# Will this change to a Trainium2 kernel pass its check?

The kernel runs 3 model parts in a row (bertb, ebf, cerebras) on the 8 cores of one Trainium2 chip. It is written with Tile and Bass and kept as a source tree under src/, which a build step joins into one file. The check builds it, runs it in the instruction-level simulator with the race detector on, and compares the outputs with a reference. The source before the change passes.

## The change

~~~diff
--- a/src/bertb/attend.py
+++ b/src/bertb/attend.py
@@ -1,7 +1,7 @@
 from src.bertb import project
 from src.bertb.config import LOC, SEG0, T
 from src.bertb.project import windows
-from src.common import exchange
+from src.common import exchange, tables
 from src.common.mm import accumulate
 from src.common.types import ACT, ALU, AX
 CHUNKS = (("a", 1024, 256), ("a", 512, 512), ("b", 256, 480), ("a", 0, 512), ("b", 0, 256))
@@ -86,7 +86,7 @@
     nc.vector.wait_ge(s.act, n.act + 2 * c + 2)
     if head == "a":
         if q0 == 0:
-            nc.vector.wait_ge(s.pool, n.pool + 1)
+            nc.vector.wait_ge(s.pool, n.pool + 4)
         nc.vector.tensor_tensor(t["mixa"][:, q0 : q0 + nq], num, rinv, ALU.mult).then_inc(att["mv"], 1)
         return
     dve = n.dve + 2 * (c // 2 - 1)
@@ -121,7 +121,7 @@
     nc.tensor.wait_ge(s.act, n.act)
     nc.tensor.wait_ge(s.dve, n.dve)
     nc.tensor.wait_ge(s.pool, 12)
-    nc.scalar.preload_act_table_set("natural_log_exp_and_others")
+    tables.load(k, tables.LOG_EXP)
     nc.scalar.wait_ge(s.pe, n.pe)
     nc.vector.wait_ge(s.pe, n.pe)
     for edge in (slice(SEG0 - 4, SEG0), slice(T, T + 8)):
@@ -133,7 +133,6 @@
     turn(k, 0, 0)
     turn(k, 0, 1)
     row_copy(k, 0)
-    n = project.half_of_b(k, n)
     nc.tensor.wait_ge(s.act, n.act + 3)
     n = n._replace(pe=n.pe + 3, act=n.act + 3)
     for e in range(3):
@@ -148,7 +147,7 @@
                 mix(k, n, c - 1)
             for item in ahead(c, i):
                 if item == (score, 2, 0, 0):
-                    nc.tensor.wait_ge(s.dve, n.dve)
+                    nc.tensor.wait_ge(s.pool, n.pool)
                 run(k, item)
             if i == 6 and c + 1 < len(CHUNKS):
                 row_copy(k, c + 1)
--- a/src/bertb/norms.py
+++ b/src/bertb/norms.py
@@ -1,5 +1,5 @@
 from src.bertb.config import EPS
-from src.common import norm, transpose
+from src.common import norm, tables, transpose
 from src.common.mm import cols, halves, pair, warm
 from src.common.types import ALU
 from src.common.vec import column
@@ -28,6 +28,7 @@
     stats0(k, n._replace(dve=n.dve + 4, pool=n.pool + 2), x0, True)
     nc.scalar.wait_ge(s.dve, n.dve + 8)
     norm.normalize(nc, s, t["zhat0"][:], x0, t["stat"], 128, 0)
+    tables.load(k, tables.GELU)
     warm(k, 1, 5)
     nc.tensor.wait_ge(s.dve, n.dve + 4)
     transpose.to_psum(nc, s, k.arena, t["zhat1"], t["ident"], 120, (4, 5))
--- a/src/bertb/project.py
+++ b/src/bertb/project.py
@@ -1,6 +1,6 @@
 from concourse import bass
-from src.bertb.config import HEAD, SEG0, T
-from src.bertb.plan import B_KQV
+from src.bertb.config import HALF, HEAD, SEG0, T
+from src.bertb.plan import B_KQV, PE_ATTEND
 from src.common.mm import accumulate
 from src.common.types import ACT, ALU
 CHUNKS = ((0, 512), (512, 512), (1024, 256))
@@ -94,21 +94,22 @@
     nc.scalar.copy(t["vab"][:, 4 * c : 4 * c + tiles, :, 0:HEAD], v).then_inc(s.act, 1)
 def half_of_b(k, n):
     nc, s, par = k.nc, k.s, k.t["par"]
-    nc.vector.memset(k.t["qbn"][:, T:], 0.0).then_inc(s.dve, 1)
-    nc.vector.wait_ge(s.act, n.act)
-    nc.vector.wait_ge(s.dve, n.dve + 1)
-    out = k.t["qb"][0:64, :]
+    nc.gpsimd.wait_ge(s.pool, n.pool)
+    nc.gpsimd.memset(k.t["qbn"][:, T:], 0.0).then_inc(s.pool, 1)
+    nc.gpsimd.wait_ge(s.act, n.act)
+    nc.gpsimd.wait_ge(s.pe, PE_ATTEND)
+    nc.gpsimd.wait_ge(s.pool, n.pool + 1)
     tokens = k.t["qbn"][:, 0:SEG0].rearrange("p (r q) -> p r q", r=8)
-    parts = (
-        (out[:, 0:256].rearrange("p (r q) -> p r q", r=8), lambda half: tokens[:, :, 32 * half : 32 * half + 32]),
-        (out[:, 256:].rearrange("p (w q) -> p w q", w=24), lambda half: windows(k.t["qbn"], SEG0 - 4 + 20 * half, 20)),
-    )
-    for dst, src in parts:
-        nc.vector.tensor_scalar(dst, src(0), par[0:64, 1:2], None, ALU.mult).then_inc(s.dve, 1)
-    for i, (dst, src) in enumerate(parts):
-        nc.vector.wait_ge(s.dve, n.dve + 2 + i)
-        nc.vector.scalar_tensor_tensor(dst, src(1), par[0:64, 0:1], dst, ALU.mult, ALU.add).then_inc(s.dve, 1)
-    return n._replace(dve=n.dve + 5)
+    halves = k.t["qb"][0:64, :], k.t["send"][0:64].rearrange("p r q -> p (r q)")[:, 0 : 8 * HALF]
+    for half, out in enumerate(halves):
+        keep = par[0:64, 1 - half : 2 - half]
+        first = out[:, 0:256].rearrange("p (r q) -> p r q", r=8)
+        nc.gpsimd.tensor_scalar(first, tokens[:, :, 32 * half : 32 * half + 32], keep, None, ALU.mult).then_inc(s.pool, 1)
+        segs = out[:, 256:].rearrange("p (w q) -> p w q", w=24)
+        nc.gpsimd.tensor_scalar(segs, windows(k.t["qbn"], SEG0 - 4 + 20 * half, 20), keep, None, ALU.mult).then_inc(s.pool, 1)
+    nc.gpsimd.wait_ge(s.pool, n.pool + 5)
+    nc.gpsimd.tensor_tensor(halves[0], halves[0], halves[1], ALU.add).then_inc(s.pool, 1)
+    return n._replace(pool=n.pool + 6)
 def windows(tensor, first, width):
     rows, cols = tensor.shape
     return bass.AP(tensor, first, [[cols, rows], [32, 24], [1, width]])
--- a/src/cerebras/out.py
+++ b/src/cerebras/out.py
@@ -1,6 +1,6 @@
 from src.cerebras.config import COLS, head_a
 from src.cerebras.plan import B_O
-from src.common import exchange, stream
+from src.common import exchange, stream, tables
 from src.common.mm import accumulate, warm
 from src.common.types import F32
 def emit(k, n):
@@ -23,5 +23,6 @@
         nc.scalar.copy(t["row_own"][:, i, 0:COLS], bank(i)).then_inc(s.act, 1)
         nc.gpsimd.wait_ge(s.act, n.act + i + 1)
         exchange.gather(k, t["row_all"][:, :, i, :].bitcast(F32), t["row_own"][:, i, :].bitcast(F32), "row2" + "ab"[i], "R p f -> S p R f")
+    tables.load(k, tables.GELU)
     return n._replace(pe=n.pe + 2, dve=n.dve + 2, act=n.act + 2)
 
--- a/src/cerebras/project.py
+++ b/src/cerebras/project.py
@@ -1,5 +1,6 @@
 from src.cerebras.config import SCALE, T
 from src.cerebras.plan import B_V
+from src.common import tables
 from src.common.mm import accumulate, cols, warm
 from src.common.types import ACT, ALU
 def transposed(k, name, bank):
@@ -10,9 +11,10 @@
 def emit(k, n):
     nc, s, t = k.nc, k.s, k.t
     bias = cols(t["bqk2"], 0, 4)
+    tables.load(k, tables.LOG_EXP)
+    warm(k, 7, 10)
     nc.tensor.wait_ge(s.dve, n.dve)
     nc.tensor.wait_ge(s.act, n.act)
-    warm(k, 7, 10)
     nc.tensor.wait_ge(s.rx["hand"], 16)
     transposed(k, "k", 1)
     nc.vector.wait_ge(s.rx["hand"], 16)
--- /dev/null
+++ b/src/common/tables.py
@@ -0,0 +1,6 @@
+LOG_EXP = "natural_log_exp_and_others"
+GELU = "gelu_apprx_tanh_and_others"
+SILU = "silu_and_others"
+def load(k, name):
+    k.nc.scalar.preload_act_table_set(name)
+
--- a/src/ebf/attend.py
+++ b/src/ebf/attend.py
@@ -1,5 +1,5 @@
 from src.bertb.plan import ATT
-from src.common import stream
+from src.common import stream, tables
 from src.common.mm import accumulate
 from src.common.types import ACT, ALU, AX
 from src.ebf import conv
@@ -67,6 +67,7 @@
     k.nc.tensor.wait_ge(k.s.act, n.act)
     score(k, n, 0)
     score(k, n, 1)
+    tables.load(k, tables.LOG_EXP)
     k.nc.scalar.wait_ge(k.s.pool, n.pool)
     exponential(k, n, 0)
 def emit(k, n):
--- a/src/ebf/merge.py
+++ b/src/ebf/merge.py
@@ -1,4 +1,4 @@
-from src.common import stream
+from src.common import stream, tables
 from src.common.mm import accumulate, cols, pair
 from src.common.types import ACT, ALU
 from src.common.vec import column
@@ -60,6 +60,7 @@
             nc.vector.wait_ge(s.pe, n.pe + g + 1)
             nc.vector.tensor_copy(out, k.arena.bank(g, 128, 4 * OWN).rearrange("p (c q) -> p c q", c=4)).then_inc(s.dve, 1)
     nc.tensor.wait_ge(s.pool, n.pool)
+    tables.load(k, tables.SILU)
     for i in range(2):
         stream.arrived(nc.tensor, s, k.u[f"ebf_merge{i}"])
     for c in range(12):
--- a/src/schedule.py
+++ b/src/schedule.py
@@ -57,8 +57,9 @@
     ebf_load.position_bias(k)
     n = project.frames(k, n)
     n = project.emit(k, n)
+    n = project.half_of_b(k, n)
+    n = attend.emit(k, n)
     n = ffn.pads(k, n)
-    n = attend.emit(k, n)
     n = attend.send_segs(k, n)
     n = attend.send_rest(k, n)
     padded = n.pool
~~~

## Review

The diff moves half_of_b from src/bertb/attend.py into src/schedule.py and shifts it to the gpsimd queue, so the order of phases matters first. Which calls stand before and after project.emit in src/schedule.py, and how do the counts n flow through them?

~~~text
$ cat -n src/schedule.py | sed -n '1,80p'
1	from contextlib import ExitStack
2	from src.bertb import attend, ffn, load, norms, output, project
3	from src.bertb import plan as bertb_plan
4	from src.cerebras import attend as cer_attend
5	from src.cerebras import fold
6	from src.cerebras import load as cer_load
7	from src.cerebras import mlp as cer_mlp
8	from src.cerebras import out as cer_out
9	from src.cerebras import output as cer_output
10	from src.cerebras import plan as cer_plan
11	from src.cerebras import project as cer_project
12	from src.common import arena as A
13	from src.common import consts, exchange, sems, stream, vec
14	from src.common.kernel import Kernel
15	from src.common.types import BF16, Counts
16	from src.ebf import attend as ebf_attend
17	from src.ebf import gate, hand, merge, mlp, norm_in, taps
18	from src.ebf import load as ebf_load
19	from src.ebf import output as ebf_output
20	from src.ebf import plan as ebf_plan
21	from src.ebf import project as ebf_project
22	def run(tc, ins, outs):
23	    nc = tc.nc
24	    with ExitStack() as stack:
25	        arena = A.Arena(nc, stack)
26	        t = consts.tensors(arena) | bertb_plan.tensors(arena) | ebf_plan.tensors(arena) | cer_plan.tensors(arena)
27	        shapes = {"y0": [1280, 768], "y1": [768, 768], "y1_all": [256, 768], "xpad": [264, 768], "pbpad": [12, ebf_plan.PB]}
28	        dram = {name: nc.dram_tensor(f"{name}_rows", shape, BF16) for name, shape in shapes.items()}
29	        k = Kernel(nc, sems.alloc(tc), t, {}, arena, ins, dram)
30	        done = {(k.s.done, 1): [dram["y0"][:]], (k.s.done, 2): [dram["y1"][:]], (k.s.done, 3): [t["y2_all0"][:]]}
31	        rest = done[k.s.done, 4] = [x[:] for name, x in t.items() if name != "y2_all0"] + [arena.psum[:]]
32	        rest += [dram[x][:] for x in ("y1_all", "xpad", "pbpad")]
33	        with tc.tile_critical(name="stack", done=done):
34	            first_loads(k)
35	            pid = nc.sync.partition_id()
36	            k.u.update(stream.place(arena, bertb_plan.units(ins) + ebf_plan.units(ins, dram["pbpad"], pid) + cer_plan.units(ins, pid)))
37	            rest += [u.tensor[:] for u in k.u.values()]
38	            n = bertb(k, pid)
39	            n = ebf(k, n, pid)
40	            cerebras(k, n, pid)
41	        store(tc, outs, dram, t, pid)
42	def first_loads(k):
43	    consts.load_id(k.nc, k.s, k.t)
44	    load.first_sync(k)
45	    load.first_act(k)
46	def bertb(k, pid):
47	    nc, s, t = k.nc, k.s, k.t
48	    n = consts.emit(nc, s, Counts(), t)
49	    load.first_pool(k)
50	    early = [u for u in k.u.values() if not u.after]
51	    stream.load(nc, s, early[:6])
52	    load.rows_sync(k)
53	    load.own_sync(k, pid)
54	    stream.load(nc, s, early[6:])
55	    vec.load(nc, s, k.ins, t["vec_rows"])
56	    cer_load.columns(k, pid)
57	    ebf_load.position_bias(k)
58	    n = project.frames(k, n)
59	    n = project.emit(k, n)
60	    n = ffn.pads(k, n)
61	    n = attend.emit(k, n)
62	    n = attend.send_segs(k, n)
63	    n = attend.send_rest(k, n)
64	    padded = n.pool
65	    n = ffn.zero_rows(k, n)
66	    load.late_sync(k)
67	    ebf_load.rows(k, n.pool)
68	    ffn.residual(k)
69	    n = vec.transpose(nc, s, n, k.arena, t["vec_rows"], t["ident"], t["vec"], 4)
70	    n = ffn.project(k, n, padded)
71	    exchange.grant(k, "kv_free", pe=n.pe)
72	    stream.load(nc, s, [u for u in k.u.values() if 0 < u.after <= ebf_plan.PE_ATTEND])
73	    n = norms.norm_a(k, n)
74	    n = taps.gate(k, n)
75	    n = taps.merge(k, n)
76	    before_up = n
77	    ffn.up(k, n)
78	    n = ffn.down(k, before_up)
79	    n = norms.norm_m1(k, n, bertb_plan.PE_DOWN + 1)
80	    return taps.select(k, n)
~~~

src/schedule.py lines 58-64 show project.frames, project.emit, ffn.pads, attend.emit, send_segs, send_rest, padded; the diff puts half_of_b before attend.emit and ffn.pads after it. From the hunks in src/bertb/attend.py: which lines use n.pool, n.dve and absolute pool counts, and who reads qb, send and qbn?

~~~text
$ cat -n src/bertb/attend.py | sed -n '1,80p'
1	from src.bertb import project
2	from src.bertb.config import LOC, SEG0, T
3	from src.bertb.project import windows
4	from src.common import exchange
5	from src.common.mm import accumulate
6	from src.common.types import ACT, ALU, AX
7	CHUNKS = (("a", 1024, 256), ("a", 512, 512), ("b", 256, 480), ("a", 0, 512), ("b", 0, 256))
8	KEYS = ((0, 512), (512, 512), (1024, 256))
9	N_KEY = T // 128
10	N_UNIT = sum(-(-q // 128) for _, _, q in CHUNKS)
11	RING = 4
12	def units(c):
13	    _, q0, nq = CHUNKS[c]
14	    return [(q0 + u, min(128, nq - u)) for u in range(0, nq, 128)]
15	def unit0(c):
16	    return sum(len(units(i)) for i in range(c))
17	def mix_bank(c):
18	    return 7 - c % 2
19	def score(k, c, u, piece):
20	    nc, att = k.nc, k.s.att
21	    head, (q, m) = CHUNKS[c][0], units(c)[u]
22	    key, n = KEYS[piece]
23	    j = 3 * (unit0(c) + u) + piece
24	    ps = k.arena.bank(j % 3, m, n)
25	    pair = (k.t[f"q{head}"][:, q : q + m], k.t[f"k{head}"][:, key : key + n])
26	    accumulate(nc, ps, [pair], after=(att["mx"], j - 2) if j >= 3 else None).then_inc(att["sc"], 1)
27	    nc.vector.wait_ge(att["sc"], j + 1)
28	    nc.vector.tensor_reduce(k.t["pm"][0:m, j % 12 : j % 12 + 1], ps, AX.X, ALU.max).then_inc(att["mx"], 1)
29	def negate(k, c, u):
30	    nc, att = k.nc, k.s.att
31	    m, g = units(c)[u][1], unit0(c) + u
32	    nc.vector.wait_ge(att["mx"], 3 * g + 3)
33	    if g >= 8:
34	        nc.vector.wait_ge(att["rw"], g - 7)
35	    nc.vector.tensor_reduce(k.t["nm"][0:m, g % 8 : g % 8 + 1], k.t["pm"][0:m, 3 * g % 12 : 3 * g % 12 + 3], AX.X, ALU.max, negate=True).then_inc(att["nm"], 1)
36	def turn(k, c, u):
37	    nc, att = k.nc, k.s.att
38	    m, g = units(c)[u][1], unit0(c) + u
39	    nc.tensor.wait_ge(att["nm"], g + 1)
40	    if u == 0 and c >= 2:
41	        nc.tensor.wait_ge(att["mv"], c - 1)
42	    row = k.arena.bank(mix_bank(c), 1, m, 128 * u, row0=64)
43	    nc.tensor.matmul(row, k.t["nm"][0:m, g % 8 : g % 8 + 1], k.t["ident"][0:m, 0:m], start=True, stop=True).then_inc(att["rw"], 1)
44	def row_copy(k, c):
45	    head, q0, nq = CHUNKS[c]
46	    k.nc.scalar.wait_ge(k.s.att["rw"], unit0(c + 1))
47	    k.nc.scalar.copy(k.t[f"q{head}"][64:65, q0 : q0 + nq], k.arena.bank(mix_bank(c), 1, nq, row0=64)).then_inc(k.s.att["rc"], 1)
48	def turned(k, e):
49	    nc, att = k.nc, k.s.att
50	    c, i = e // N_KEY, e % N_KEY
51	    head, q0, nq = CHUNKS[c]
52	    if i == 0:
53	        nc.tensor.wait_ge(att["rc"], c + 1)
54	    keys, queries = k.t[f"k{head}"][:, 128 * i : 128 * i + 128], k.t[f"q{head}"][:, q0 : q0 + nq]
55	    accumulate(nc, k.arena.bank(3 + e % 3, 128, nq), [(keys, queries)], after=(att["ex"], e - 2) if e >= 3 else None).then_inc(att["st"], 1)
56	def exponential(k, c, i):
57	    nc, att = k.nc, k.s.att
58	    nq, e = CHUNKS[c][2], N_KEY * c + i
59	    nc.scalar.wait_ge(att["st"], e + 1)
60	    if e >= RING:
61	        nc.scalar.wait_ge(att["av"], e - RING + 1)
62	    nc.scalar.activation(out=k.t["pt"][:, e % RING, 0:nq], in_=k.arena.bank(3 + e % 3, 128, nq), func=ACT.Exp).then_inc(att["ex"], 1)
63	def product(k, c, i):
64	    nc, att = k.nc, k.s.att
65	    head, _, nq = CHUNKS[c]
66	    e = N_KEY * c + i
67	    values, exps = k.t["vab"][:, i, "ab".index(head), :], k.t["pt"][:, e % RING, 0:nq]
68	    accumulate(
69	        nc, k.arena.bank(mix_bank(c), 128, nq), [(values, exps)], start=i == 0, stop=i == N_KEY - 1, after=(att["ex"], e + 1)
70	    ).then_inc(att["av"], 1)
71	def log_sum(k, n, c):
72	    nc, s, att, t = k.nc, k.s, k.s.att, k.t
73	    nq = CHUNKS[c][2]
74	    nc.scalar.wait_ge(att["av"], N_KEY * (c + 1))
75	    if c:
76	        nc.scalar.wait_ge(att["mv"], c)
77	    nc.scalar.activation(out=t["rinv"][:, 0:nq], in_=k.arena.bank(mix_bank(c), 64, nq, row0=64), func=ACT.Ln).then_inc(s.act, 1)
78	def inverse(k, n, c):
79	    rinv = k.t["rinv"][:, 0 : CHUNKS[c][2]]
80	    k.nc.scalar.wait_ge(k.s.act, n.act + 2 * c + 1)
~~~

The first part of src/bertb/attend.py is being read beside this one. From the hunks at lines 86, 121, 133 and 148: how do the waits on s.pool and s.dve stand in mix, emit and the send functions, and which counts do they return?

~~~text
$ cat -n src/bertb/attend.py | sed -n '81,160p'
81	    k.nc.scalar.activation(out=rinv, in_=rinv, func=ACT.Exp, scale=-1.0).then_inc(k.s.act, 1)
82	def mix(k, n, c):
83	    nc, s, att, t = k.nc, k.s, k.s.att, k.t
84	    head, q0, nq = CHUNKS[c]
85	    num, rinv = k.arena.bank(mix_bank(c), 64, nq), t["rinv"][:, 0:nq]
86	    nc.vector.wait_ge(s.act, n.act + 2 * c + 2)
87	    if head == "a":
88	        if q0 == 0:
89	            nc.vector.wait_ge(s.pool, n.pool + 1)
90	        nc.vector.tensor_tensor(t["mixa"][:, q0 : q0 + nq], num, rinv, ALU.mult).then_inc(att["mv"], 1)
91	        return
92	    dve = n.dve + 2 * (c // 2 - 1)
93	    for half in range(2):
94	        nc.vector.tensor_scalar(t["kept"][:, half, 0:nq], rinv, t["par"][0:64, 1 - half : 2 - half], None, ALU.mult).then_inc(s.dve, 1)
95	    for half in range(2):
96	        nc.vector.wait_ge(s.dve, dve + 1 + half)
97	        out = t["send"][64:128]
98	        if q0 == 0:
99	            out, by = out[:, :, 32 * half : 32 * half + 32], lambda ap: ap.rearrange("p (r q) -> p r q", r=8)
100	        else:
101	            out = out[:, :, 64:].rearrange("p r (g q) -> p g r q", g=3)[:, :, :, 20 * half : 20 * half + 20]
102	            by = lambda ap: ap.rearrange("p (g r q) -> p g r q", g=3, r=8)
103	        op = nc.vector.tensor_tensor(out, by(num), by(t["kept"][:, half, 0:nq]), ALU.mult)
104	    op.then_inc(att["mv"], 1)
105	PIECES = [(c, u, piece) for c in range(len(CHUNKS)) for u in range(len(units(c))) for piece in range(3)]
106	EARLY = 12
107	def step(j):
108	    return (j - EARLY) * 25 // 30 if j < 42 else 26 + (j - 42) * 3 // 2
109	def ahead(c, i):
110	    out = [(score, *PIECES[j]) for j in range(EARLY, len(PIECES)) if step(j) == N_KEY * c + i]
111	    if i in (5, 6) and c + 1 < len(CHUNKS):
112	        u = len(units(c + 1))
113	        out += [(turn, c + 1, j) for j in range(u) if (j == u - 1) == (i == 6)]
114	    return out
115	def run(k, item):
116	    item[0](k, *item[1:])
117	    if item[0] is score and item[3] == 2:
118	        negate(k, *item[1:3])
119	def emit(k, n):
120	    nc, s = k.nc, k.s
121	    nc.tensor.wait_ge(s.act, n.act)
122	    nc.tensor.wait_ge(s.dve, n.dve)
123	    nc.tensor.wait_ge(s.pool, 12)
124	    nc.scalar.preload_act_table_set("natural_log_exp_and_others")
125	    nc.scalar.wait_ge(s.pe, n.pe)
126	    nc.vector.wait_ge(s.pe, n.pe)
127	    for edge in (slice(SEG0 - 4, SEG0), slice(T, T + 8)):
128	        nc.vector.memset(k.t["mixa"][:, edge], 0.0)
129	    for c in range(3):
130	        for piece in PIECES[4 * c : 4 * c + 4]:
131	            run(k, (score, *piece))
132	        project.values(k, n, c)
133	    turn(k, 0, 0)
134	    turn(k, 0, 1)
135	    row_copy(k, 0)
136	    n = project.half_of_b(k, n)
137	    nc.tensor.wait_ge(s.act, n.act + 3)
138	    n = n._replace(pe=n.pe + 3, act=n.act + 3)
139	    for e in range(3):
140	        turned(k, e)
141	    for c in range(len(CHUNKS)):
142	        for i in range(N_KEY):
143	            exponential(k, c, i)
144	            if i == 1 and c:
145	                log_sum(k, n, c - 1)
146	            if i == 3 and c:
147	                inverse(k, n, c - 1)
148	                mix(k, n, c - 1)
149	            for item in ahead(c, i):
150	                if item == (score, 2, 0, 0):
151	                    nc.tensor.wait_ge(s.dve, n.dve)
152	                run(k, item)
153	            if i == 6 and c + 1 < len(CHUNKS):
154	                row_copy(k, c + 1)
155	            product(k, c, i)
156	            if N_KEY * c + i + 3 < N_KEY * len(CHUNKS):
157	                turned(k, N_KEY * c + i + 3)
158	    log_sum(k, n, c)
159	    inverse(k, n, c)
160	    mix(k, n, c)
~~~

Lines 81-160 showed mix waiting on n.pool + 1, and emit waiting on the literal pool count 12. Score and turned, shown in lines 1-80, read qb; the diff now puts a tensor wait on s.pool n.pool before score 2,0,0. The file goes on past line 160: which pool increments do send_segs and send_rest make, and what do they send from mixa and send?

~~~text
$ cat -n src/bertb/attend.py | sed -n '160,215p'
160	    mix(k, n, c)
161	    return n._replace(act=n.act + 2 * len(CHUNKS), dve=n.dve + 4)
162	def send_segs(k, n):
163	    nc, s, t = k.nc, k.s, k.t
164	    nc.gpsimd.wait_ge(s.att["mv"], 2)
165	    nc.gpsimd.wait_ge(s.pool, n.pool)
166	    segs = windows(t["mixa"], SEG0 - 4, 40).rearrange("p (g r) q -> p g r q", g=3)
167	    nc.gpsimd.tensor_copy(t["send"][0:64, :, 64:].rearrange("p r (g q) -> p g r q", g=3), segs).then_inc(s.pool, 1)
168	    nc.gpsimd.wait_ge(s.att["mv"], 3)
169	    nc.gpsimd.wait_ge(s.pool, n.pool + 1)
170	    scatter(k, slice(64, LOC), "mix0a")
171	    return n._replace(pool=n.pool + 1)
172	def send_rest(k, n):
173	    nc, s, t = k.nc, k.s, k.t
174	    nc.gpsimd.wait_ge(s.att["mv"], 4)
175	    nc.gpsimd.tensor_copy(t["send"][0:64, :, 0:64], t["mixa"][:, 0:SEG0].rearrange("p (r q) -> p r q", r=8)).then_inc(s.pool, 1)
176	    nc.gpsimd.wait_ge(s.att["mv"], 5)
177	    nc.gpsimd.wait_ge(s.pool, n.pool + 1)
178	    scatter(k, slice(0, 64), "mix0b")
179	    return n._replace(pool=n.pool + 1)
180	def scatter(k, cols, sem):
181	    exchange.scatter(k, k.t["recv"][:, :, cols], k.t["send"][:, :, cols], sem, "R p S f -> S p R f")
~~~

The diff moves ffn.pads in src/schedule.py from before attend.emit (line 60) to after it. From that hunk: which engine does ffn.pads run on, what does it write and wait for, and how many increments does it add to n.pool?

~~~text
$ cat -n src/bertb/ffn.py | sed -n '1,70p'
1	from src.bertb.config import LOC, WIDE
2	from src.bertb.plan import ATT, B_DOWN, B_O, PE_VEC
3	from src.common import stream
4	from src.common.mm import accumulate, pair
5	from src.common.types import ACT
6	from src.common.vec import column
7	COLS = (slice(0, 64), slice(64, WIDE))
8	ORDER = (1, 0)
9	def halves(k, i, bank):
10	    if i:
11	        return [pair(k.arena, bank, 128)[:, b] for b in range(2)]
12	    return [k.arena.bank(bank, 64, 384, row0=64 * b) for b in range(2)]
13	def pads(k, n):
14	    k.nc.gpsimd.wait_ge(k.s.pe, PE_VEC)
15	    for name in ("recv", "x1T", "hidT"):
16	        k.nc.gpsimd.memset(k.t[name][:, :, LOC:], 0.0).then_inc(k.s.pool, 1)
17	    return n._replace(pool=n.pool + 3)
18	def zero_rows(k, n):
19	    k.nc.gpsimd.memset(k.t["rows1"][:], 0.0).then_inc(k.s.pool, 1)
20	    return n._replace(pool=n.pool + 1)
21	def residual(k):
22	    nc, s, t = k.nc, k.s, k.t
23	    nc.tensor.wait_ge(s.first["own"], 64)
24	    nc.tensor.wait_ge(s.first["rows0"], 32)
25	    nc.tensor.wait_ge(s.att["mx"], ATT["mx"])
26	    for i in ORDER:
27	        rows, m = ((64, 64), (120, 128))[i]
28	        for b, ps in enumerate(halves(k, i, 2 * i)):
29	            part = slice(384 * b, 384 * b + 384)
30	            accumulate(nc, ps, [(t["ident"][0:rows, 0:m], t["own"][0:rows, i, part])], stop=False)
31	            accumulate(nc, ps, [(t["ones"][:, 0:m], t["rows0"][:, B_O + 384 * b : B_O + 384 * b + 384])], start=False, stop=False)
32	def project(k, n, pool):
33	    nc, s, t = k.nc, k.s, k.t
34	    wo = [k.u[f"bertb_wo{h}"] for h in range(2)]
35	    for w in wo:
36	        stream.arrived(nc.tensor, s, w)
37	    nc.tensor.wait_ge(s.pool, pool)
38	    for i in ORDER:
39	        nc.tensor.wait_ge(s.rx["mix0b" if i == 0 else "mix0a"], 16)
40	        for r in range(8):
41	            for b, ps in enumerate(halves(k, i, 2 * i)):
42	                w = wo[r % 2].tensor[:, r // 2, 384 * b : 384 * b + 384]
43	                op = accumulate(nc, ps, [(t["recv"][:, r, COLS[i]], w)], start=False, stop=r == 7)
44	        op.then_inc(s.pe, 1)
45	    return n._replace(pe=n.pe + 2)
46	def up(k, n):
47	    nc, s, t = k.nc, k.s, k.t
48	    nc.tensor.wait_ge(s.dve, n.dve)
49	    nc.tensor.wait_ge(s.act, n.act)
50	    for h in range(24):
51	        w = k.u[f"bertb_up{h // 6}"]
52	        if h % 6 == 0:
53	            stream.arrived(nc.tensor, s, w)
54	        ps, free = k.arena.bank(h % 4, 128, LOC), (s.act, n.act + h - 3) if h >= 4 else None
55	        weights = lambda c: w.tensor[:, c, 128 * (h % 6) : 128 * (h % 6) + 128]
56	        accumulate(nc, ps, [(weights(c), t["x1T"][:, c, 0:LOC]) for c in range(6)], after=free).then_inc(s.pe, 1)
57	        nc.scalar.wait_ge(s.pe, n.pe + h + 1)
58	        bias = t["vec"][:, column("bertb_b_up") + h : column("bertb_b_up") + h + 1]
59	        nc.scalar.activation(out=t["hidT"][:, h, 0:LOC], in_=ps, func=ACT.Gelu_apprx_tanh, bias=bias).then_inc(s.act, 1)
60	    return n._replace(pe=n.pe + 24, act=n.act + 24)
61	def down(k, n):
62	    nc, s, t = k.nc, k.s, k.t
63	    for i in ORDER:
64	        m = (64, 128)[i]
65	        for b, ps in enumerate(halves(k, i, 4 + 2 * i)):
66	            bias = t["rows0"][:, B_DOWN + 384 * b : B_DOWN + 384 * b + 384]
67	            accumulate(nc, ps, [(t["ones"][:, 0:m], bias)], stop=False)
68	            for c in range(3):
69	                accumulate(nc, ps[:, 128 * c : 128 * c + 128], [(t["x1T"][:, 3 * b + c, COLS[i]], t["ident"][:])], start=False, stop=False)
70	    for i in ORDER:
~~~

The diff rewrites half_of_b in src/bertb/project.py with gpsimd waits on s.act n.act, s.pe PE_ATTEND and s.pool n.pool. From that hunk: who writes qbn, with which increments, and which counts does project.emit return?

~~~text
$ cat -n src/bertb/project.py | sed -n '1,80p'
1	from concourse import bass
2	from src.bertb.config import HEAD, SEG0, T
3	from src.bertb.plan import B_KQV
4	from src.common.mm import accumulate
5	from src.common.types import ACT, ALU
6	CHUNKS = ((0, 512), (512, 512), (1024, 256))
7	SELECT = 8
8	def frames(k, n):
9	    nc, s, t = k.nc, k.s, k.t
10	    nc.gpsimd.wait_ge(s.pool, n.pool)
11	    for name in ("qa", "ka", "kb", "qb"):
12	        nc.gpsimd.memset(t[name][64:128, :], 0.0).then_inc(s.pool, 1)
13	    nc.gpsimd.wait_ge(s.pool, n.pool + 4)
14	    for head in range(2):
15	        nc.gpsimd.memset(t["vab"][:, :, head, HEAD:], 1.0).then_inc(s.pool, 1)
16	    nc.gpsimd.wait_ge(s.pool, n.pool + 6)
17	    for name in ("ka", "kb"):
18	        nc.gpsimd.memset(t[name][64:65, :], 1.0).then_inc(s.pool, 1)
19	    return n._replace(pool=n.pool + 8)
20	def select(k, n):
21	    nc, s, par = k.nc, k.s, k.t["par"]
22	    rows = k.t["rows0"][0:1, B_KQV : B_KQV + 576].rearrange("p (i c) -> p i c", i=3)
23	    nc.vector.wait_ge(s.first["row"], 48)
24	    nc.vector.wait_ge(s.dve, n.dve)
25	    for i, (w, p) in enumerate([(rows, 1)] + [(k.t["wkqv"][:, i], 128) for i in range(3)]):
26	        if i:
27	            nc.vector.wait_ge(s.first["w" + "kqv"[i - 1]], 16)
28	        nc.vector.tensor_scalar(w[:, :, 0:64], w[:, :, 0:64], par[0:p, 1:2], None, ALU.mult).then_inc(s.dve, 1)
29	        nc.vector.wait_ge(s.dve, n.dve + 2 * i + 1)
30	        nc.vector.scalar_tensor_tensor(w[:, :, 0:64], w[:, :, 128:192], par[0:p, 0:1], w[:, :, 0:64], ALU.mult, ALU.add).then_inc(s.dve, 1)
31	def transposes(k, n, lo, hi):
32	    nc, s, t = k.nc, k.s, k.t
33	    for i in range(lo, hi):
34	        bank = i % 4
35	        nc.tensor.wait_ge(s.first[f"x{i // 2}"], 16)
36	        if i >= 4:
37	            nc.tensor.wait_ge(s.act if i % 2 else s.dve, (n.act if i % 2 else n.dve) + evacs(i - 4))
38	        for c in range(6):
39	            op = nc.tensor.transpose(k.arena.bank16(bank, 128, 128, 128 * c), t["xs"][:, i, 128 * c : 128 * c + 128], t["ident"][:])
40	        op.then_inc(s.pe, 1)
41	        src = k.arena.bank16(bank, 128, 768).rearrange("p (c q) -> p c q", c=6)
42	        dst = t["xT"][:, :, 128 * i : 128 * i + 128]
43	        pe = n.pe + i + 2 * (i // 4) + 1
44	        if i % 2:
45	            nc.scalar.wait_ge(s.pe, pe)
46	            nc.scalar.copy(dst, src).then_inc(s.act, 1)
47	        else:
48	            nc.vector.wait_ge(s.pe, pe)
49	            nc.vector.tensor_copy(dst, src).then_inc(s.dve, 1)
50	def evacs(i):
51	    return i // 2 + 1 + 2 * (i // 4) + (SELECT if i % 2 == 0 and i >= 4 else 0)
52	def chunk(k, n, c):
53	    nc, s, t = k.nc, k.s, k.t
54	    lo, size = CHUNKS[c]
55	    done = min(4 * c + 4, 10)
56	    for j in range(2):
57	        g = 2 * c + j
58	        if c == 0:
59	            nc.tensor.wait_ge(s.dve, n.dve + 2 + 4 + 2 * j)
60	        if j == 0:
61	            nc.tensor.wait_ge(s.act, n.act + done // 2 + g)
62	            nc.tensor.wait_ge(s.dve, n.dve + done // 2 + g + (SELECT if c else 0))
63	        ps = k.arena.bank(4 + g % 4, 128, size)
64	        accumulate(nc, ps, [(t["wkqv"][:, j, i, 0:128], t["xT"][:, i, lo : lo + size]) for i in range(6)], stop=False)
65	        bias = t["rows0"][:, B_KQV + 192 * j : B_KQV + 192 * j + 128]
66	        accumulate(nc, ps, [(bias, t["ones"][:, 0:size])], start=False).then_inc(s.pe, 1)
67	        nc.vector.wait_ge(s.pe, n.pe + done + g + 1)
68	        nc.scalar.wait_ge(s.pe, n.pe + done + g + 1)
69	        a, b = (t["ka"], t["kb"]) if j == 0 else (t["qa"], t["qbn"])
70	        scale = 0.125 if j else 1.0
71	        nc.vector.tensor_scalar(a[0:64, lo : lo + size], ps[0:64], scale, None, ALU.mult).then_inc(s.dve, 1)
72	        nc.scalar.activation(out=b[0:64, lo : lo + size], in_=ps[64:128], func=ACT.Copy, scale=scale).then_inc(s.act, 1)
73	def emit(k, n):
74	    k.nc.tensor.wait_ge(k.s.pool, 4)
75	    for c in range(3):
76	        transposes(k, n, 4 * c, min(4 * c + 4, 10))
77	        if c == 0:
78	            select(k, n._replace(dve=n.dve + 2))
79	        chunk(k, n, c)
80	    return n._replace(pe=n.pe + 16, act=n.act + 11, dve=n.dve + 11 + SELECT)
~~~

The diff imports PE_ATTEND and uses send rows 0 to 63 as scratch in half_of_b. From that import, in src/bertb/plan.py: what value has PE_ATTEND, and what are the shapes and placements of send, qb, qbn, par and mixa?

~~~text
$ cat -n src/bertb/plan.py | sed -n '1,75p'
1	from concourse import bass
2	from src.bertb.config import D, HALF, LOC, T, WIDE
3	from src.common import arena as A
4	from src.common.stream import Unit, by_chunks
5	from src.common.types import BF16, F32
6	PAD = T + 8
7	def tensors(arena):
8	    first = [
9	        ("xs", [128, 10, D], BF16, 0),
10	        ("xT", [128, 6, PAD], BF16, 15360),
11	        ("wkqv", [128, 3, 6, 192], BF16, 30816),
12	        ("ka", [128, T], BF16, 42336),
13	        ("kb", [128, T], BF16, 44896),
14	        ("qa", [128, T], BF16, 47456),
15	        ("qbn", [64, PAD], BF16, 50016),
16	        ("qb", [128, 8 * HALF], BF16, 52608),
17	        ("vab", [128, 10, 2, 128], BF16, 54080),
18	        ("recv", [128, 8, WIDE], BF16, 59200),
19	        ("rows0", [128, 2112], BF16, 62272),
20	        ("own", [120, 2, D], BF16, 67136),
21	        ("gm_bm", [120, 2, D], BF16, 70208),
22	        ("pm", [128, 12], F32, 73280),
23	        ("nm", [128, 16], BF16, 73344),
24	        ("y0a", [128, 384], BF16, 73568),
25	        ("y0b", [120, D], BF16, 75104),
26	    ]
27	    over_xs = [
28	        ("pt", [128, 4, 512], BF16, 0),
29	        ("mixa", [64, PAD], BF16, 4096),
30	        ("send", [128, 8, LOC], BF16, 6688),
31	        ("rinv", [64, 512], F32, 9632),
32	        ("kept", [64, 2, 480], F32, 11680),
33	    ]
34	    ffn = [
35	        ("zhat0", [128, 384], BF16, 15392),
36	        ("zhat1", [120, D], BF16, 16896),
37	        ("x1T", [128, 6, WIDE], BF16, 18432),
38	        ("hidT", [128, 24, WIDE], BF16, 20736),
39	        ("tmp0", [128, 384], F32, 15392),
40	        ("gm_bm0", [128, 2, 384], BF16, 33024),
41	        ("tmp1", [120, D], F32, 29952),
42	    ]
43	    return A.table(arena, A.WORK, A.END, first + over_xs + ffn)
44	PE_PROJECT, PE_ATTEND, PE_VEC, PE_OUT, PE_NORM, PE_UP, PE_DOWN, PE_END = 0, 16, 19, 22, 24, 28, 52, 57
45	ATT = {"sc": 48, "mx": 48, "nm": 16, "rw": 16, "rc": 5, "st": 50, "ex": 50, "av": 50, "mv": 5}
46	B_KQV, B_O, B_DOWN = 0, 576, 1344
47	def units(ins):
48	    wo, up, down = ins["bertb_w_o"], ins["bertb_w_up"], ins["bertb_w_down"]
49	    lo, hi = slice(0, 64), slice(64, 128)
50	    out = []
51	    for h in range(2):
52	        a = bass.AP(wo, 128 * h * D, [[D, 64], [192 * D, 4], [1, D]])
53	        b = bass.AP(wo, 64 * D, [[D, 64], [192 * D, 4], [1, D]])
54	        out.append(Unit(f"bertb_wo{h}", [128, 4, D], [(lo, a), (hi, b)], PE_NORM))
55	    for b in range(4):
56	        src = up[:, 768 * b : 768 * b + 768].rearrange("(k p) n -> p k n", p=128)
57	        out.append(Unit(f"bertb_up{b}", [128, 6, 768], by_chunks(src, 3), PE_UP + 6 * b + 6))
58	    for b in range(4):
59	        src = down[768 * b : 768 * b + 768, :].rearrange("(k p) n -> p k n", p=128)
60	        out.append(Unit(f"bertb_down{b}", [128, 6, D], by_chunks(src, 3), PE_DOWN + b + 2))
61	    return out
~~~

src/bertb/plan.py lines 15, 16, 29, 30 and 44 show qbn, qb, mixa, send and the PE counts; par is not there: send lies at 6688 inside xs and PE_ATTEND is 16, PE_VEC 19; half_of_b waits 16, pads waits 19 before clearing x1T and hidT over xT. The chain 12, 18, 21, 22 meets n.pool + 4. Open: the diff moves warm(k, 7, 10) ahead of the s.dve and s.act waits in src/cerebras/project.py. Which phases precede it in src/schedule.py?

~~~text
$ cat -n src/schedule.py | sed -n '81,150p'
81	def ebf(k, n, pid):
82	    n = norm_in.emit(k, n)
83	    n = ebf_project.keys(k, n)
84	    n = ebf_project.values(k, n)
85	    ebf_project.send(k, n)
86	    n = taps.prob_rows(k, n)
87	    n = norms.norm_m0(k, n, bertb_plan.PE_END)
88	    output.send(k, n)
89	    exchange.grant(k, "hand_free", dve=n.dve)
90	    n = gate.up(k, n)
91	    n = ebf_project.queries(k, n)
92	    queries = n
93	    n = gate.scale(k, n)
94	    ebf_attend.begin(k, queries._replace(pe=n.pe))
95	    n = gate.gains(k, n)
96	    n = taps.late_pads(k, n)
97	    n = ebf_attend.emit(k, n)
98	    n = cer_load.zero(k, n)
99	    cer_load.rows(k, n, pid)
100	    stream.load(k.nc, k.s, [u for u in k.u.values() if u.after > ebf_plan.PE_ATTEND])
101	    n = merge.project(k, n)
102	    n = merge.emit(k, n)
103	    n = fold.bias_column(k, n)
104	    n = mlp.norm_m(k, n)
105	    normed = n.dve
106	    n = fold.keys_queries(k, n, 3)
107	    n = mlp.turn(k, n, normed)
108	    before_up = n
109	    mlp.up(k, n, n.dve)
110	    n = fold.weights(k, n, "kq", ebf_plan.PE_NORM_M + 1)
111	    n = mlp.down(k, before_up._replace(dve=n.dve))
112	    n = hand.norm_rows(k, n)
113	    normed = n.dve
114	    n = fold.values(k, n, 1)
115	    n = hand.send(k, n, normed)
116	    n = fold.weights(k, n, "v", ebf_plan.PE_HAND + 1)
117	    exchange.grant(k, "cer_free", dve=n.dve)
118	    ebf_output.send(k, n)
119	    exchange.collect(k, "out0", output.SENDS)
120	    return n
121	def cerebras(k, n, pid):
122	    n = cer_load.masks(k, n)
123	    cer_load.residual(k, pid)
124	    n = cer_project.emit(k, n)
125	    n = cer_attend.emit(k, n)
126	    n = cer_out.emit(k, n)
127	    n = cer_mlp.norm_m(k, n)
128	    exchange.collect(k, "out1", ebf_output.SENDS)
129	    n = cer_mlp.up(k, n)
130	    n = cer_mlp.down(k, n)
131	    for i in range(2):
132	        n = cer_mlp.total(k, n, i)
133	        cer_output.send(k, n, i)
134	        exchange.collect(k, "out2" + "ab"[i], 1)
135	    exchange.leave(k, 14, output.SENDS + ebf_output.SENDS + 2)
136	def store(tc, outs, dram, t, pid):
137	    nc = tc.nc
138	    with tc.If(pid == 0):
139	        for i in range(2):
140	            nc.sync.dma_start(out=outs[i][:, :], in_=dram[f"y{i}"][:, :])
141	        for i in range(2):
142	            nc.sync.dma_start(out=outs[2][128 * i : 128 * i + 128, :], in_=t[f"y2_all{i}"][:])
~~~

Lines 114-124 of src/schedule.py answer it: fold.values, hand.send, fold.weights and cer_load.masks precede cer_project.emit. The open hazard is a bank that warm(k, 7, 10) overwrites before its evacuation. From fold.values and fold.weights in that list: which PSUM banks do they fill, and which engines empty them with which increments?

~~~text
$ cat -n src/cerebras/fold.py | sed -n '1,75p'
1	from src.cerebras.plan import B_V
2	from src.common import stream
3	from src.common.mm import accumulate, cols
4	from src.common.types import ALU
5	from src.common.vec import column
6	def bias_column(k, n):
7	    b = column("cerebras_b_a")
8	    k.nc.vector.tensor_copy(k.t["ba2"][:], k.t["vec"][:, b : b + 12]).then_inc(k.s.dve, 1)
9	    return n._replace(dve=n.dve + 1)
10	def keys_queries(k, n, bank):
11	    nc, s, t = k.nc, k.s, k.t
12	    nc.tensor.wait_ge(s.dve, n.dve)
13	    for j, name in enumerate("qk"):
14	        w = k.u[f"cerebras_{name}"]
15	        stream.arrived(nc.tensor, s, w)
16	        for a in range(2):
17	            ps = k.arena.bank(bank, 128, 1, 2 * j + a)
18	            op = accumulate(nc, ps, [(w.tensor[:, c, 128 * a : 128 * a + 128], t["ba2"][:, c : c + 1]) for c in range(12)])
19	    op.then_inc(s.pe, 1)
20	    nc.vector.wait_ge(s.pe, n.pe + 1)
21	    bias = t["vec"][:, column("cerebras_b_q") : column("cerebras_b_k") + 2]
22	    nc.vector.tensor_tensor(t["bqk2"][:], k.arena.bank(bank, 128, 4), bias, ALU.add).then_inc(s.dve, 1)
23	    return n._replace(pe=n.pe + 1, dve=n.dve + 1)
24	def values(k, n, bank):
25	    nc, s, t = k.nc, k.s, k.t
26	    w = k.u["cerebras_v"]
27	    stream.arrived(nc.tensor, s, w)
28	    row = k.arena.bank(bank, 1, 256)
29	    accumulate(nc, row, [(t["ba2"][:, c : c + 1], w.tensor[:, c, :]) for c in range(12)]).then_inc(s.pe, 1)
30	    nc.vector.wait_ge(s.first["row2"], 64)
31	    nc.vector.wait_ge(s.pe, n.pe + 1)
32	    b_v = t["rows2"][0:1, B_V : B_V + 256]
33	    nc.vector.tensor_tensor(b_v, row, b_v, ALU.add).then_inc(s.dve, 1)
34	    return n._replace(pe=n.pe + 1, dve=n.dve + 1)
35	def weights(k, n, names, pe):
36	    nc, s = k.nc, k.s
37	    gain = cols(k.t["vec"], column("cerebras_g_a"), 12)
38	    nc.vector.wait_ge(s.pe, pe)
39	    for j, name in enumerate(names):
40	        w, dve = k.u[f"cerebras_{name}"].tensor, n.dve + 12 * j
41	        for c in range(6):
42	            nc.vector.tensor_scalar(w[:, c], w[:, c], gain[c], None, ALU.mult).then_inc(s.dve, 1)
43	        for c in range(6):
44	            nc.vector.wait_ge(s.dve, dve + c + 1)
45	            nc.vector.scalar_tensor_tensor(w[:, c], w[:, c + 6], gain[c + 6], w[:, c], ALU.mult, ALU.add).then_inc(s.dve, 1)
46	    return n._replace(dve=n.dve + 12 * len(names))
~~~

src/cerebras/fold.py shows values writing the caller's bank, 1, and weights touching no PSUM at all, so fold leaves bank 7 alone there. In src/schedule.py hand.norm_rows stands before values, and hand.send between values and weights. Which banks do these two fill, is bank 7 among them, and which engine's copy and which increment empties it, with or without a wait on the tensor queue?

~~~text
$ cat -n src/ebf/hand.py | sed -n '1,60p'
1	from src.common import exchange, norm
2	from src.common.mm import halves
3	from src.ebf.config import EPS
4	def norm_rows(k, n):
5	    nc, s, t = k.nc, k.s, k.t
6	    m, x = 32, t["y1"][0:32, :]
7	    nc.gpsimd.wait_ge(s.tx, 96)
8	    nc.gpsimd.wait_ge(s.dve, n.dve)
9	    nc.gpsimd.wait_ge(s.act, n.act)
10	    exchange.gather(k, k.dram["y1_all"][:, :], x, "seg2", "R p f -> S (R p) f")
11	    nc.vector.wait_ge(s.dve, n.dve)
12	    nc.vector.wait_ge(s.act, n.act)
13	    norm.stats(nc, s, n.dve, n.pool, halves(x), t["stat"], m, 0, EPS, t["par"], shift=False)
14	    norm.apply(nc, s, n.dve + 3, n.pool + 2, t["xhat3"][:], x, t["stat"], m, 0)
15	    return n._replace(dve=n.dve + 4, pool=n.pool + 2)
16	def send(k, n, dve):
17	    nc, s, t = k.nc, k.s, k.t
18	    m = 32
19	    nc.tensor.wait_ge(s.dve, dve)
20	    for c in range(6):
21	        op = nc.tensor.transpose(k.arena.bank16(0, 128, m, m * c), t["xhat3"][:, 128 * c : 128 * c + 128], t["ident"][0:m, 0:m])
22	    op.then_inc(s.pe, 1)
23	    nc.vector.wait_ge(s.pe, n.pe + 1)
24	    nc.vector.tensor_copy(t["hand_own"][:].rearrange("p c q -> p (c q)"), k.arena.bank16(0, 128, 6 * m)).then_inc(s.dve, 1)
25	    exchange.granted(k, "hand_free")
26	    nc.gpsimd.wait_ge(s.dve, n.dve + 1)
27	    to, mine = t["hand_all"][:].rearrange("p r c q -> p r (c q)"), t["hand_own"][:].rearrange("p c q -> p (c q)")
28	    exchange.gather(k, to, mine, "hand", "R p f -> S p R f")
29	    return n._replace(dve=n.dve + 1, pe=n.pe + 1)
~~~

hand.send fills bank 0, not 7, and its tensor wait at line 19 needs s.dve at normed, behind the vector waits of lines 11-12 on s.dve and s.act. From warm in the diff, and from wait_ge(s.pool, 12): what does warm issue, which literal waits on s.pool does src hold, which functions add to the pool count, and does masks use the tensor engine?

~~~text
$ grep -rnE 'def warm|warm\(|tensor\.matmul|s\.pool, [0-9A-Z]|preload_act|pool=[0-9n]|def masks|bank\(7|iota|select\(' src
src/ebf/norm_in.py:11:    warm(k, 5, 16)
src/ebf/norm_in.py:21:    return n._replace(dve=n.dve + 10, pool=n.pool + 2, act=n.act + 6, pe=n.pe + 2)
src/ebf/hand.py:15:    return n._replace(dve=n.dve + 4, pool=n.pool + 2)
src/ebf/mlp.py:15:    return n._replace(dve=n.dve + 4, pool=n.pool + 2, act=n.act + 1)
src/ebf/gate.py:29:    return n._replace(pe=n.pe + 26, act=n.act + 24, dve=n.dve + 5, pool=n.pool + 1)
src/ebf/gate.py:53:    nc.gpsimd.tensor_tensor(t["var_g"][:, 1:2], t["var_g"][:, 0:1], t["par"][0:LOC, 4:5], ALU.pow).then_inc(s.pool, 1)
src/ebf/taps.py:8:    k.nc.gpsimd.tensor_scalar(b_q, b_q, 0.125, None, ALU.mult).then_inc(k.s.pool, 1)
src/ebf/taps.py:10:    return n._replace(pool=n.pool + 13)
src/ebf/taps.py:13:    k.nc.gpsimd.tensor_scalar(mid, mid, 1.0, None, ALU.add).then_inc(k.s.pool, 1)
src/ebf/taps.py:16:    return n._replace(pool=n.pool + 13)
src/ebf/taps.py:17:def select(k, n):
src/ebf/taps.py:18:    k.nc.gpsimd.memset(k.t["ones_f"][:], 1.0).then_inc(k.s.pool, 1)
src/ebf/taps.py:20:        k.nc.gpsimd.memset(k.t[name][..., first:], 0.0).then_inc(k.s.pool, 1)
src/ebf/taps.py:22:    k.nc.gpsimd.tensor_copy(k.t["sel"][:, 0:OWN].rearrange("p (g q) -> p g q", g=3), own(k.t["ident"][0:LOC, 0:LOC])).then_inc(k.s.pool, 1)
src/ebf/taps.py:23:    return n._replace(pool=n.pool + 5)
src/ebf/taps.py:26:    k.nc.gpsimd.memset(k.t["prob"][96:128], 0.0).then_inc(k.s.pool, 1)
src/ebf/taps.py:28:    return n._replace(pool=n.pool + 1)
src/ebf/taps.py:32:        k.nc.gpsimd.memset(k.t[name][:, :, OWN:], 0.0).then_inc(k.s.pool, 1)
src/ebf/taps.py:33:    return n._replace(pool=n.pool + 2)
src/ebf/taps.py:39:        k.nc.gpsimd.tensor_tensor(t[out][:, c], eye, tap.unsqueeze(2).broadcast_to(shape), ALU.mult).then_inc(k.s.pool, 1)
src/schedule.py:80:    return taps.select(k, n)
src/common/mm.py:3:        op = nc.tensor.matmul(out, lhsT, rhs, start=start and i == 0, stop=stop and i == len(pairs) - 1)
src/common/mm.py:7:def warm(k, bank, n):
src/common/mm.py:9:        k.nc.tensor.matmul(k.arena.bank(bank, 128, 512), k.t["ident"][:], k.t["ones"][:], start=True, stop=True)
src/common/norm.py:16:    nc.gpsimd.tensor_scalar(col(VAR), col(VAR), eps, None, ALU.add).then_inc(s.pool, 1)
src/common/norm.py:18:    nc.gpsimd.tensor_tensor(col(RSTD), col(VAR), par[0:m, 4:5], ALU.pow).then_inc(s.pool, 1)
src/common/norm.py:22:    nc.gpsimd.tensor_scalar(col(SHIFT), col(MEAN), col(RSTD), -1.0, ALU.mult, ALU.mult).then_inc(s.pool, 1)
src/common/consts.py:27:    nc.gpsimd.memset(t["ident"][:], 0.0).then_inc(s.pool, 1)
src/common/consts.py:28:    nc.gpsimd.memset(t["flip"][:], 0.0).then_inc(s.pool, 1)
src/common/consts.py:31:        nc.gpsimd.affine_select(
src/common/consts.py:33:        ).then_inc(s.pool, 1)
src/common/consts.py:44:    return n._replace(pool=n.pool + 4, dve=n.dve + 10)
src/common/sems.py:25:        pool=new("pool"),
src/cerebras/mlp.py:22:        warm(k, 1, (14, 6)[i])
src/cerebras/mlp.py:37:    return n._replace(dve=n.dve + 18, pool=n.pool + 4, act=n.act + 10, pe=n.pe + 4)
src/cerebras/mlp.py:80:    warm(k, 2, (8, 4)[i])
src/cerebras/project.py:15:    warm(k, 7, 10)
src/cerebras/load.py:14:    k.nc.gpsimd.memset(k.t["rows2"][:], 0.0).then_inc(k.s.pool, 1)
src/cerebras/load.py:15:    return n._replace(pool=n.pool + 1)
src/cerebras/load.py:23:def masks(k, n):
(71 lines in all)
~~~

src/common/mm.py lines 7-9 show warm writing all 512 columns of its bank from ident and ones; consts.py line 44 adds 4 to pool, so 4 + 8 = 12 in frames; the literal-wait list was cut at 40 of 71 lines, so it stays incomplete. From src/cerebras/load.py line 23: does masks fill PSUM, bank 7 in particular, or write ident or ones right before the moved warm?

~~~text
$ cat -n src/cerebras/load.py | sed -n '10,60p'
10	            row = k.t["vec_rows"][c % 128 + i : c % 128 + i + 1, c // 128, :]
11	            k.nc.sync.dma_start(out=row, in_=k.ins[name][bass.ds(first, 128)].unsqueeze(0)).then_inc(k.s.first["vec2"], 16)
12	def zero(k, n):
13	    k.nc.gpsimd.wait_ge(k.s.dve, n.dve)
14	    k.nc.gpsimd.memset(k.t["rows2"][:], 0.0).then_inc(k.s.pool, 1)
15	    return n._replace(pool=n.pool + 1)
16	def rows(k, n, pid):
17	    nc, t, ins = k.nc, k.t["rows2"], k.ins
18	    nc.sync.wait_ge(k.s.pool, n.pool)
19	    for i, first in enumerate((pid % 2 * 256, 128)):
20	        nc.sync.dma_start(out=t[0:1, B_V + 128 * i : B_V + 128 * i + 128], in_=ins["cerebras_b_v"][bass.ds(first, 128)].unsqueeze(0)).then_inc(k.s.first["row2"], 16)
21	    for col, name in ((B_O, "cerebras_b_o"), (B_DOWN, "cerebras_b_down")):
22	        nc.sync.dma_start(out=t[0:1, col : col + COLS], in_=ins[name][:].unsqueeze(0)).then_inc(k.s.first["row2"], 16)
23	def masks(k, n):
24	    nc, s, mask, par = k.nc, k.s, k.t["mask"], k.t["par"]
25	    nc.gpsimd.memset(mask[:, 0:2, :], 0.0).then_inc(s.pool, 1)
26	    nc.gpsimd.wait_ge(s.pool, n.pool + 1)
27	    for i in range(2):
28	        nc.gpsimd.affine_select(
29	            out=mask[:, i, :], in_=mask[:, i, :], compare_op=ALU.is_ge, fill=MASKED, base=128 * i, pattern=[[-1, T]], channel_multiplier=1
30	        ).then_inc(s.pool, 1)
31	    nc.vector.wait_ge(s.pool, n.pool + 3)
32	    nc.vector.tensor_scalar(mask[:, 2, :], mask[:, 0, :], par[:, 1:2], None, ALU.mult).then_inc(s.dve, 1)
33	    nc.vector.wait_ge(s.dve, n.dve + 1)
34	    nc.vector.scalar_tensor_tensor(mask[:, 2, :], mask[:, 1, :], par[:, 0:1], mask[:, 2, :], ALU.mult, ALU.add).then_inc(s.dve, 1)
35	    return n._replace(pool=n.pool + 3, dve=n.dve + 2)
36	def residual(k, pid):
37	    k.nc.sync.wait_ge(k.s.rx["seg2"], 16)
38	    rows = k.dram["y1_all"][:, bass.ds(pid % 4 * COLS, COLS)].rearrange("(i p) n -> p i n", p=128)
39	    k.nc.sync.dma_start(out=k.t["xs2"][:], in_=rows).then_inc(k.s.first["xs2"], 16)
~~~

src/cerebras/load.py lines 23-35 show masks using gpsimd and vector on the mask tile, with no tensor work and no PSUM, so it holds nothing in bank 7. The remaining doubts are the table names in the libraries and the banks of mlp.down, neither of which was read. Does the changed kernel pass the check, given the orders followed through bertb and the moved warm?

## Verdict

1. half_of_b moves to gpsimd ahead of attend.emit, using send rows 0-63 as scratch; ffn.pads follows attend.emit; warm(k, 7, 10) precedes two waits; table loads are added.
2. Scratch: 736 columns end at 6688 + 1472 = 8160, inside xs. Before the change half_of_b wrote only qbn and qb, outside xs, while vector in attend.emit already wrote mixa inside the bytes of xs. The wait on PE 16 covers 10 transposes plus 6 increments from 3 chunks (project.py 40, 66, 80), so xs is read out. mixa ends at 4096 + 2576 = 6672, rinv starts at 9632.
3. qbn: act 11 covers the copies of line 72; the tail memset is awaited at pool n + 1.
4. qb: score (2,0,0) is piece 18, step 5, hence in ahead; its wait is pool 12 + 6 = 18, after both halves are added.
5. Counts: 4 + 8 = 12, half_of_b 18, pads 21, send_segs 22 = n.pool + 4, so mix still waits for the mixa copy. send_segs waits for 21 before overwriting scratch.
6. Cycle: pads needs PE 19, given by values before piece 18; send_segs needs mv 2, from chunks 0 and 1, before the chunk 3 wait. No cycle.
7. warm: fold.values uses bank 1, hand bank 0, masks no PSUM; hand.py 11-19 puts earlier evacuations before the tensor queue. mlp.down was not read: open, likely harmless.
8. Table names and loading rules were not read: open, weighed as likely valid. The weightiest risk, step 5, holds.

Forecast: passes.

## The check

~~~text
tile_stack_bertb_ebf_cerebras.py: 44 modules, 2090 lines
Relative error of output 0 in the simulator: 3.541e-03
Relative error of output 1 in the simulator: 5.658e-03
Relative error of output 2 in the simulator: 6.468e-03
1 passed
~~~

## What the pass rests on

The result was that the kernel passes with three outputs within 6.468e-03 relative error, as weighed. The wait with the new offset, n.pool + 4 in mix, is three above the old one because the three increments of ffn.pads now come after attend.emit. Does lowering it by one, to where ffn.pads ends, let the vector write of mixa meet the gpsimd read in send_segs unordered?

In src/bertb/attend.py mix for chunk 3 writes mixa columns 0 to 511, while send_segs on gpsimd reads a window of mixa from SEG0 - 4 on, overlapping the last four columns. The wait for n.pool + 4 is 18 + 4 = 22: three memsets of ffn.pads and then the copy of send_segs. With n.pool + 3 the vector engine waits for the pads alone, so nothing orders its write after the copy's read of mixa, and the race detector should report a race condition.

~~~diff
--- a/src/bertb/attend.py
+++ b/src/bertb/attend.py
@@ -86,7 +86,7 @@
     nc.vector.wait_ge(s.act, n.act + 2 * c + 2)
     if head == "a":
         if q0 == 0:
-            nc.vector.wait_ge(s.pool, n.pool + 4)
+            nc.vector.wait_ge(s.pool, n.pool + 3)
         nc.vector.tensor_tensor(t["mixa"][:, q0 : q0 + nq], num, rinv, ALU.mult).then_inc(att["mv"], 1)
         return
     dve = n.dve + 2 * (c // 2 - 1)
~~~

Data race: RaceCondition on mixa between the gpsimd tensor_copy at line 166 of src/bertb/attend.py and the vector tensor_tensor of mix at line 90; the build itself succeeds.

~~~text
tile_stack_bertb_ebf_cerebras.py: 44 modules, 2090 lines
E   concourse.bass_interp.WorkerRaceCondition: Worker process crashed during simulation: 1 (exit code 1), 2 (exit code 1), 3 (exit code 1), 4 (exit code 1), 5 (exit code 1), 6 (exit code 1), 7 (exit code 1), 8 (exit code 1)
E   Worker 1 raised bass_rust.RaceCondition: Single-core race (core 0)
E   WRITE(timed_kernel/mixa_122) without proper synchronization with prior op READ(timed_kernel/mixa_122) which is Pool instruction #30, but this WRITE is only synchronized with Pool instructions through #29.
E   Prior Instruction I-1169 :  PL TensorCopy wait:S[pool]>=21 out=[dt.bfloat16@timed_kernel/send_123_set+64:[[1472, 64], [40, 3], [184, 8], [1, 40]]] in=[dt.bfloat16@timed_kernel/mixa_122_set+508:[[1288, 64], [32, 24], [1, 40]]]  update:S[pool]++1 layer=timed_kernel
E   Current Instruction I-1121 : DVE TensorTensor wait:S[pool]>=21 out=[dt.bfloat16@timed_kernel/mixa_122_set:[[1288, 64], [1, 512]]] in=[dt.float32@psum_set+3072:[[4096, 64], [1, 512]], dt.float32@timed_kernel/rinv_124_set:[[512, 64], [1, 512]]] op=AluOpType.mult  update:S[att_mv]++1 layer=timed_kernel
E   Prior READ AP: PhysicalAccessPattern(ap=[[1288, 64], [32, 24], [1, 40]], offset=508, dtype=dt.bfloat16, dynamic_ap_info=None, memref='timed_kernel/mixa_122', memsetref='timed_kernel/mixa_122_set', shape_register=None, bass_ap=None)
E   Current WRITE AP: PhysicalAccessPattern(ap=[[1288, 64], [1, 512]], offset=0, dtype=dt.bfloat16, dynamic_ap_info=None, memref='timed_kernel/mixa_122', memsetref='timed_kernel/mixa_122_set', shape_register=None, bass_ap=None)
E   Shadow view of prior READ:470
E   Shadow view of current WRITE:522
E   Prior Instruction Traceback:
E     File "test_sim_stack_bertb_ebf_cerebras.py", line 1161, in test_tile_stack_bertb_ebf_cerebras
E       _rtest()
E     File "test_sim_stack_bertb_ebf_cerebras.py", line 867, in test_tile_stack_bertb_ebf_cerebras
E       _ret = tile_stack_bertb_ebf_cerebras_kernel(tc, ins, outs)
E     File "src/main.py:15, in tile_stack_bertb_ebf_cerebras_kernel
E       schedule__run(tc, ins, outs)
E     File "src/schedule.py:38, in schedule__run
E       n = schedule__bertb(k, pid)
E     File "src/schedule.py:63, in schedule__bertb
E       n = bertb_attend__send_segs(k, n)
E     File "src/bertb/attend.py:166, in bertb_attend__send_segs
E       nc.gpsimd.tensor_copy(t["send"][0:64, :, 64:].rearrange("p r (g q) -> p g r q", g=3), segs).then_inc(s.pool, 1)
E   Current Instruction Traceback:
E     File "test_sim_stack_bertb_ebf_cerebras.py", line 1161, in test_tile_stack_bertb_ebf_cerebras
E       _rtest()
E     File "test_sim_stack_bertb_ebf_cerebras.py", line 867, in test_tile_stack_bertb_ebf_cerebras
E       _ret = tile_stack_bertb_ebf_cerebras_kernel(tc, ins, outs)
E     File "src/main.py:15, in tile_stack_bertb_ebf_cerebras_kernel
E       schedule__run(tc, ins, outs)
E     File "src/schedule.py:38, in schedule__run
E       n = schedule__bertb(k, pid)
E     File "src/schedule.py:61, in schedule__bertb
E       n = bertb_attend__emit(k, n)
E     File "src/bertb/attend.py:147, in bertb_attend__emit
E       bertb_attend__mix(k, n, c - 1)
E     File "src/bertb/attend.py:90, in bertb_attend__mix
E       nc.vector.tensor_tensor(t["mixa"][:, q0 : q0 + nq], num, rinv, common_types__ALU.mult).then_inc(att["mv"], 1)
E   caused by RuntimeError: in instruction I-1121: OpDebugInfo(OpDebugInfoData { op_name: None, tensorizer_id: None, filename: Some("tile_stack_bertb_ebf_cerebras.py"), lineno: Some(484), bass_funcname: Some("bertb_attend__mix"), kernel_name: Some("test_tile_stack_bertb_ebf_cerebras:timed_kernel"), 
E   (The other workers' errors are in this exception's `raised`, and on stderr.)
1 failed
~~~

## Why

In src/bertb/attend.py, mix for chunk 3 has the vector engine write mixa columns 0 to 511, while the gpsimd copy in send_segs reads mixa from column 508. After the change, s.pool stands at 18 after half_of_b, 21 after the three memsets of ffn.pads and 22 after that copy, so n.pool + 4 waits for the copy. With n.pool + 3, the only difference, the run ended in RaceCondition: the write waited for s.pool 21, one increment short. The runs do not isolate the scratch in send, the qb wait or the moved warm.

In the source before the change and in the passing version, mix's pool target for chunk 3 counted the send_segs copy; in the changed source, a target one lower failed.

Read before the verdict: src/schedule.py:1-80, src/bertb/attend.py:1-80, src/bertb/attend.py:81-160, src/bertb/attend.py:160-215, src/bertb/ffn.py:1-70, src/bertb/project.py:1-80, src/bertb/plan.py:1-75, src/schedule.py:81-150, src/cerebras/fold.py:1-75, src/ebf/hand.py:1-60, src/cerebras/load.py:10-60.
